# Will this change to a Trainium2 kernel pass its check?

The kernel runs 3 model parts in a row (whispd, granmoe, helium) on the 8 cores of one Trainium2 chip. It is written with Tile and Bass and kept as a source tree under src/, which a build step joins into one file. The check builds it, runs it in the instruction-level simulator with the race detector on, and compares the outputs with a reference. The source before the change passes.

## The change

~~~diff
--- a/src/common/consts.py
+++ b/src/common/consts.py
@@ -4,6 +4,8 @@
 def emit(k):
     t, dve, pool, d = k.t, k.dve, k.pool, k.sem("consts.dve")
     dve.memset(t.ident[:], 0.0)
+    dve.memset(t.seat[0:96], 0.0)
+    dve.memset(t.seat[96:97], 1.0)
     dve.memset(t.mask[:, 0:192], 0.0)
     dve.memset(t.mask[:, 192:288], HIDDEN)
     dve.memset(t.mask_t[:, 0:2, :], 0.0)
@@ -17,7 +19,7 @@
         last = dve.memset(tensor[64:128], value)
     last.then_inc(d, 1)
     wait(k, pool, ("consts.dve", 1))
-    selects = ((t.ident[:], NE, 1, 128), (t.mask[:, 96:192], GE, 1, 96), (t.mask_t[:, 1, :], GE, -1, 96))
+    selects = ((t.ident[:], NE, 1, 128), (t.mask[:, 96:192], GE, 1, 96), (t.mask_t[:, 1, :], GE, -1, 96), (t.seat[0:96], NE, 1, 96))
     for step, (out, op, sign, n) in enumerate(selects):
         wait(k, pool, ("consts.pool", step))
         fill = 1.0 if op == NE else HIDDEN
--- a/src/common/plan.py
+++ b/src/common/plan.py
@@ -2,6 +2,7 @@
 from src.common.kinds import BF16
 PLACES, END = lay("consts", 0, [
     ("ident", [128, 128], BF16),
+    ("seat", [97, 96], BF16),
     ("ones", [1, 192], BF16),
     ("quarter", [1, 96], BF16),
     ("mask", [96, 288], BF16),
--- a/src/schedule.py
+++ b/src/schedule.py
@@ -26,7 +26,9 @@
     k.locate()
     vectors.fetch(k, k.pool, "keys", loads.group(k, "keys"))
     consts.emit(k)
+    consts.below_keys(k, 0, 3)
     vectors.fetch(k, k.pool, "values", loads.group(k, "values"))
+    vectors.fetch(k, k.pool, "out", loads.below_x(k))
     exchange.meet(k)
     for name in ("cross", "mlp"):
         vectors.fetch(k, k.pool, name, loads.group(k, name))
@@ -50,22 +52,24 @@
     norms.turn_in(k)
     cross_kv.product_keys(k, 0, index)
     cross_kv.keys_copied(k, 0)
+    consts.below_keys(k, 3, 8)
     cross_kv.product_values(k, 0, index)
     cross_kv.values_copied(k, 0)
     qkv.queries(k, index)
     qkv.keys(k, index)
-    qkv.values(k, index)
+    cross_kv.turned(k, 1, index)
+    cross_kv.lifted(k, 1)
     self_attn.scores(k)
     self_attn.maxima(k)
-    consts.below_keys(k, 0, 3)
+    consts.below_keys(k, 8, 12)
+    qkv.values(k, index)
     self_attn.rows(k)
     biases.values(k)
     self_attn.shift(k)
-    cross_kv.turned(k, 1, index)
-    cross_kv.lifted(k, 1)
     self_attn.mix(k)
-    warm.spin(k, 8, bank=2)
+    cross_kv.product_keys(k, 1, index)
     self_attn.turned(k)
+    cross_kv.keys_copied(k, 1)
     out_proj.gather(k, "heads", t.mix_t, t.mix_all, ("self.dve", 7))
     source_tiles(k, index)
     out_proj.project(k, "heads", index, "wo", 2, t.mix_all)
@@ -73,32 +77,29 @@
     for i in range(1, 4):
         cross_kv.turned(k, i + 1, index)
         cross_kv.lifted(k, i + 1)
-        cross_kv.product_keys(k, i, index)
-        cross_kv.keys_copied(k, i)
+        if i > 1:
+            cross_kv.product_keys(k, i, index)
+            cross_kv.keys_copied(k, i)
         cross_kv.product_values(k, i, index)
         cross_kv.values_copied(k, i)
-        if i == 1:
-            consts.below_keys(k, 3, 7)
-        if i == 2:
-            out_proj.seed_x(k, index)
     cross_kv.turned(k, 5, index)
     cross_kv.lifted(k, 5)
     cross_kv.piece(k, 0)
-    consts.below_keys(k, 7, 12)
+    out_proj.seed_x(k, index)
+    cross_q.seed(k)
     norms.other_gains(k)
 def cross_attention(k, index):
     t = k.t
     cross_kv.product_keys(k, 4, index)
     cross_kv.product_values(k, 4, index)
-    cross_q.seed(k)
+    cross_kv.product_keys(k, 5, index)
     norms.before_cross(k)
     cross_kv.keys_copied(k, 4)
+    cross_kv.keys_copied(k, 5)
     cross_kv.values_copied(k, 4)
-    cross_kv.product_keys(k, 5, index)
+    cross_kv.product_values(k, 5, index)
+    cross_kv.values_copied(k, 5)
     cross_q.emit(k, index)
-    cross_kv.product_values(k, 5, index)
-    cross_kv.keys_copied(k, 5)
-    cross_kv.values_copied(k, 5)
     cross_kv.piece(k, 1)
     cross_attn.emit(k, lambda: out_proj.seed_bias(k))
     cross_attn.finish(k)
--- a/src/whispd/biases.py
+++ b/src/whispd/biases.py
@@ -15,7 +15,7 @@
         dve.tensor_copy(out=t.k_bias[some, :, heads], in_=by_head[some, :, heads]).then_inc(k.sem("bias.dve"), 1)
 def values(k):
     t, bank = k.t, k.ps[1]
-    wait(k, k.pe, ("vec.values", 48))
+    wait(k, k.pe, ("vec.values", 32))
     for n, first in enumerate((B_CV, B_V)):
         last = row(k.pe, bank[:, 192 * n : 192 * n + 192], t.ones[0:1, 0:128], t.rows[0:1, first : first + 192], opens=n == 0)
     last.then_inc(k.sem("bias.pe"), 1)
--- a/src/whispd/config.py
+++ b/src/whispd/config.py
@@ -3,7 +3,7 @@
 WIDE = E + 1
 TILES = 12
 B_Q, B_K, B_V, B_CQ, B_CK, B_CV = (192 * i for i in range(6))
-B_O, B_CO, B_DOWN, B_UP = (1152 + 768 * i for i in range(4))
+B_CO, B_DOWN, B_UP = (1152 + 768 * i for i in range(3))
 GAIN_A, BIAS_A, GAIN_C, BIAS_C, GAIN_M, BIAS_M = (6 * i for i in range(6))
 SPEC = {
     "whispd_mem": ("core_a", None),
--- a/src/whispd/loads.py
+++ b/src/whispd/loads.py
@@ -2,7 +2,7 @@
 from src.common.vectors import as_row, by_partition
 from src.whispd import config as c
 GAINS = {"g_a": c.GAIN_A, "b_a": c.BIAS_A, "g_c": c.GAIN_C, "b_c": c.BIAS_C, "g_m": c.GAIN_M, "b_m": c.BIAS_M}
-ROWS = {"b_q": c.B_Q, "b_k": c.B_K, "b_v": c.B_V, "b_o": c.B_O, "b_ck": c.B_CK, "b_cv": c.B_CV, "b_cq": c.B_CQ, "b_co": c.B_CO, "b_up": c.B_UP, "b_down": c.B_DOWN}
+ROWS = {"b_q": c.B_Q, "b_k": c.B_K, "b_v": c.B_V, "b_ck": c.B_CK, "b_cv": c.B_CV, "b_cq": c.B_CQ, "b_co": c.B_CO, "b_up": c.B_UP, "b_down": c.B_DOWN}
 def vector(k, name):
     src = k.ins["whispd_" + name]
     if name in GAINS:
@@ -11,12 +11,14 @@
 GROUPS = {
     "gain": ("g_a", "b_a"),
     "keys": ("b_q", "b_ck", "b_k"),
-    "values": ("b_cv", "b_v", "b_o"),
+    "values": ("b_cv", "b_v"),
     "cross": ("g_c", "b_c", "b_cq"),
     "mlp": ("b_co", "g_m", "b_m", "b_up", "b_down"),
 }
 def group(k, name):
     return [vector(k, v) for v in GROUPS[name]]
+def below_x(k):
+    return [(k.t.x[96:97, i, :], as_row(k.ins["whispd_b_o"][:])) for i in range(2)]
 def _rows(k, dst, name, pieces=1, after=(), trickle=False):
     w, src, n = getattr(k.t, dst), k.ins["whispd_" + name].rearrange("(p c) n -> p c n", c=6), 6 // pieces
     return [Load(f"{dst}.{i}", w[:, n * i : n * i + n, :], src[:, n * i : n * i + n, :], after if i == 0 else (), trickle) for i in range(pieces)]
@@ -26,14 +28,15 @@
     down = [Load(f"wdown.{m}", k.t.wdown[:, m, :], down[:, m, :], trickle=True) for m in range(6)]
     mem = [Load(f"mem.{a}", k.t.mem[:, a:b, :], mem[:, a:b, :]) for a, b in ((0, 1), (1, 3), (3, 6))]
     return [
-        Load("x", k.t.x[:], k.ins["whispd_x"].rearrange("(p r) d -> r p d", p=2)),
+        Load("x", k.t.x[0:96], k.ins["whispd_x"].rearrange("(p r) d -> r p d", p=2)),
         mem[0],
         *_rows(k, "wck", "w_ck"),
         *_rows(k, "wcv", "w_cv"),
         *_rows(k, "wq", "w_q"),
         *_rows(k, "wk", "w_k"),
+        mem[1],
         *_rows(k, "wv", "w_v"),
-        *mem[1:],
+        mem[2],
         *_rows(k, "wo", "w_o", 2),
         *_rows(k, "wcq", "w_cq"),
         *_rows(k, "wco", "w_co", 6, trickle=True),
--- a/src/whispd/norms.py
+++ b/src/whispd/norms.py
@@ -6,7 +6,7 @@
 def _of(k, first):
     return k.t.gains[:, first : first + 6]
 def _tiles(k):
-    return [[(k.t.x[:, i, lo : lo + 384], lo, []) for lo in (0, 384)] for i in range(2)]
+    return [[(k.t.x[0:96, i, lo : lo + 384], lo, []) for lo in (0, 384)] for i in range(2)]
 def statistics(k, index):
     need(k, k.dve, index, "x")
     prenorm.statistics(k, "ln_a", _tiles(k))
--- a/src/whispd/out_proj.py
+++ b/src/whispd/out_proj.py
@@ -3,16 +3,14 @@
 from src.common.matmul import chain, row
 from src.common.order import wait
 from src.common.stream import need
-from src.whispd.config import B_CO, B_O, ROWS
+from src.whispd.config import B_CO, ROWS
 HALVES = ((0, 0, 512), (1, 512, 768))
 def seed_x(k, index):
     need(k, k.pe, index, "x")
-    wait(k, k.pe, ("vec.values", 48), ("bias.dve", 3), ("kv.vals", 1))
+    wait(k, k.pe, ("vec.out", 32), ("consts.pool", 4), ("bias.dve", 3), ("kv.vals", 1))
     x = k.t.x[:].rearrange("q p d -> q (p d)")
     for bank, lo, hi in HALVES:
-        out = k.ps[bank][0:ROWS, 0 : hi - lo]
-        chain(k.pe, out, [(k.t.ident[0:ROWS, 0:ROWS], x[:, ds(k.at.pe_half + lo, hi - lo)])], opens=True)
-        row(k.pe, out, k.t.ones[0:1, 0:96], k.t.rows[0:1, B_O + lo : B_O + hi])
+        chain(k.pe, k.ps[bank][0:ROWS, 0 : hi - lo], [(k.t.seat[:], x[:, ds(k.at.pe_half + lo, hi - lo)])], opens=True)
 def seed_bias(k):
     wait(k, k.pe, ("vec.mlp", 80), ("ln_c.dve", 5), ("ln_c.act", 3))
     for bank, lo, hi in HALVES:
--- a/src/whispd/plan.py
+++ b/src/whispd/plan.py
@@ -15,14 +15,14 @@
     ("wdown", [128, 6, 768], BF16),
 ])
 CONSTS, CONSTS_END = lay("consts", shared.END, [
-    ("rows", [1, 4224], BF16),
+    ("rows", [1, 3456], BF16),
     ("gains_in", [128, 36], BF16),
     ("gains", [128, 36], F32),
     ("k_bias", [128, 2, 3], F32),
     ("v_bias", [128, 2, 192], BF16),
 ])
 STATE, STATE_END = lay("state", 0, [
-    ("x", [96, 2, 768], BF16),
+    ("x", [97, 2, 768], BF16),
     ("xn", [96, 2, 768], BF16),
     ("h_t", [128, 6, 192], BF16),
     ("ln_stats", [96, 2, 2, 6], F32),
~~~

## Review

The change moves steps in src/schedule.py and adds a seat tile and a 97-row x. What order does src/schedule.py run in before the change, and which steps stand on each side of the moved ones?

~~~text
$ cat -n src/schedule.py | sed -n '1,80p'
1	from src.common import consts, exchange, stream, tables, vectors, warm
2	from src.common.order import wait
3	from src.granmoe import combine, experts, fold
4	from src.granmoe import loads as granmoe_loads
5	from src.granmoe import tokens as granmoe_tokens
6	from src.helium import attend, cache, output
7	from src.helium import loads as helium_loads
8	from src.helium import qkv as helium_qkv
9	from src.helium import tokens as helium_tokens
10	from src.whispd import biases, cross_attn, cross_kv, cross_q, handover, loads, mlp, norms, out_proj, qkv, self_attn
11	NORM = 18
12	def emit(k):
13	    early, late = granmoe_loads.weights(k)
14	    every = loads.weights(k) + early + helium_loads.caches(k) + late + helium_loads.weights(k)
15	    index = {load.name: i for i, load in enumerate(every)}
16	    enter(k, every)
17	    whispd(k, index)
18	    granmoe(k, index)
19	    helium(k, index)
20	    settle(k)
21	def enter(k, every):
22	    stream.issue(k, every, 0, 1)
23	    vectors.fetch(k, k.sp, "gain", loads.group(k, "gain"))
24	    stream.issue(k, every, 1)
25	    tables.logs(k)
26	    k.locate()
27	    vectors.fetch(k, k.pool, "keys", loads.group(k, "keys"))
28	    consts.emit(k)
29	    vectors.fetch(k, k.pool, "values", loads.group(k, "values"))
30	    exchange.meet(k)
31	    for name in ("cross", "mlp"):
32	        vectors.fetch(k, k.pool, name, loads.group(k, name))
33	    vectors.fetch(k, k.pool, "granmoe", granmoe_loads.vectors(k))
34	    vectors.fetch(k, k.pool, "helium", helium_loads.vectors(k))
35	def whispd(k, index):
36	    self_attention(k, index)
37	    cross_attention(k, index)
38	    feed_forward(k, index)
39	def self_attention(k, index):
40	    t = k.t
41	    wait(k, k.pe, ("consts.pool", 1), ("consts.dve", 2))
42	    warm.spin(k, 30, bank=3)
43	    norms.statistics(k, index)
44	    norms.normalize(k)
45	    cross_kv.turned(k, 0, index)
46	    cross_kv.lifted(k, 0)
47	    norms.first_gains(k)
48	    qkv.seed(k)
49	    biases.keys(k)
50	    norms.turn_in(k)
51	    cross_kv.product_keys(k, 0, index)
52	    cross_kv.keys_copied(k, 0)
53	    cross_kv.product_values(k, 0, index)
54	    cross_kv.values_copied(k, 0)
55	    qkv.queries(k, index)
56	    qkv.keys(k, index)
57	    qkv.values(k, index)
58	    self_attn.scores(k)
59	    self_attn.maxima(k)
60	    consts.below_keys(k, 0, 3)
61	    self_attn.rows(k)
62	    biases.values(k)
63	    self_attn.shift(k)
64	    cross_kv.turned(k, 1, index)
65	    cross_kv.lifted(k, 1)
66	    self_attn.mix(k)
67	    warm.spin(k, 8, bank=2)
68	    self_attn.turned(k)
69	    out_proj.gather(k, "heads", t.mix_t, t.mix_all, ("self.dve", 7))
70	    source_tiles(k, index)
71	    out_proj.project(k, "heads", index, "wo", 2, t.mix_all)
72	def source_tiles(k, index):
73	    for i in range(1, 4):
74	        cross_kv.turned(k, i + 1, index)
75	        cross_kv.lifted(k, i + 1)
76	        cross_kv.product_keys(k, i, index)
77	        cross_kv.keys_copied(k, i)
78	        cross_kv.product_values(k, i, index)
79	        cross_kv.values_copied(k, i)
80	        if i == 1:
~~~

Tile 1 keys were multiplied inside source_tiles and the new order moves them before self_attn.turned. What do consts.emit and below_keys increment and wait on, and what does the new select at step 3 alter?

~~~text
$ cat -n src/common/consts.py | sed -n '1,60p'
1	from src.common.kinds import ADD, FREE, GE, NE
2	from src.common.order import wait
3	HIDDEN = -float(2**100)
4	def emit(k):
5	    t, dve, pool, d = k.t, k.dve, k.pool, k.sem("consts.dve")
6	    dve.memset(t.ident[:], 0.0)
7	    dve.memset(t.mask[:, 0:192], 0.0)
8	    dve.memset(t.mask[:, 192:288], HIDDEN)
9	    dve.memset(t.mask_t[:, 0:2, :], 0.0)
10	    dve.memset(t.mask_t[:, 2, :], HIDDEN).then_inc(d, 1)
11	    dve.memset(t.ones_col[:], 1.0)
12	    dve.memset(t.quarter[:], 0.25)
13	    dve.memset(t.ones[:], 1.0).then_inc(d, 1)
14	    dve.memset(t.values[:, :, :, 64], 1.0)
15	    dve.memset(t.values_c[:, 0:6, 64:208], 1.0)
16	    for tensor, value in ((t.keys, 1.0), (t.queries, 0.0), (t.queries_c, 0.0)):
17	        last = dve.memset(tensor[64:128], value)
18	    last.then_inc(d, 1)
19	    wait(k, pool, ("consts.dve", 1))
20	    selects = ((t.ident[:], NE, 1, 128), (t.mask[:, 96:192], GE, 1, 96), (t.mask_t[:, 1, :], GE, -1, 96))
21	    for step, (out, op, sign, n) in enumerate(selects):
22	        wait(k, pool, ("consts.pool", step))
23	        fill = 1.0 if op == NE else HIDDEN
24	        pool.affine_select(out=out, in_=out, compare_op=op, fill=fill, base=0, pattern=[[-sign, n]], channel_multiplier=sign).then_inc(k.sem("consts.pool"), 1)
25	def below_keys(k, lo, hi):
26	    k.dve.memset(k.t.keys_c[64:128, lo:hi], 1.0).then_inc(k.sem("consts.below"), hi - lo)
27	def emit_folds(k):
28	    t, dve, d = k.t, k.dve, k.sem("consts.dve")
29	    with k.nc.allow_low_precision(reason="sums of one 1 and zeros"):
30	        for out, rows, n in ((t.fold24, 96, 24), (t.fold16, 128, 16), (t.fold3, 24, 3)):
31	            copies = t.ident[0:rows, 0:rows].rearrange("r (c i) -> r i c", i=n)
32	            dve.tensor_reduce(out=out[:], in_=copies, axis=FREE, op=ADD).then_inc(d, 1)
33	        dve.tensor_tensor(out=t.batch[:], in0=t.ident[0:64, 0:24], in1=t.ident[0:64, 32:56], op=ADD).then_inc(d, 1)
~~~

Line 22 of src/common/consts.py waits on consts.pool per step, and line 24 increments it once per select, so the fourth select raises its final count to 4; below_keys adds hi minus lo to consts.below. The lines of src/schedule.py ended inside source_tiles, at i == 1. Which steps follow it in cross_attention and in feed_forward?

~~~text
$ cat -n src/schedule.py | sed -n '80,150p'
80	        if i == 1:
81	            consts.below_keys(k, 3, 7)
82	        if i == 2:
83	            out_proj.seed_x(k, index)
84	    cross_kv.turned(k, 5, index)
85	    cross_kv.lifted(k, 5)
86	    cross_kv.piece(k, 0)
87	    consts.below_keys(k, 7, 12)
88	    norms.other_gains(k)
89	def cross_attention(k, index):
90	    t = k.t
91	    cross_kv.product_keys(k, 4, index)
92	    cross_kv.product_values(k, 4, index)
93	    cross_q.seed(k)
94	    norms.before_cross(k)
95	    cross_kv.keys_copied(k, 4)
96	    cross_kv.values_copied(k, 4)
97	    cross_kv.product_keys(k, 5, index)
98	    cross_q.emit(k, index)
99	    cross_kv.product_values(k, 5, index)
100	    cross_kv.keys_copied(k, 5)
101	    cross_kv.values_copied(k, 5)
102	    cross_kv.piece(k, 1)
103	    cross_attn.emit(k, lambda: out_proj.seed_bias(k))
104	    cross_attn.finish(k)
105	    out_proj.gather(k, "heads2", t.mix_t2, t.mix_all2, ("cross.mix_t", 1))
106	    mlp.seed(k)
107	    warm.spin(k, 36, bank=3)
108	    granmoe_tokens.gain(k)
109	    fold.expert(k, 0, index)
110	    consts.emit_folds(k)
111	    cache.rotation(k)
112	    out_proj.project(k, "heads2", index, "wco", 6, t.mix_all2)
113	def feed_forward(k, index):
114	    warm.spin(k, NORM, bank=3)
115	    norms.before_mlp(k)
116	    tables.gelu(k)
117	    mlp.up(k, index)
118	    mlp.quarter(k)
119	    tables.logs(k)
120	    mlp.down(k, index)
121	    handover.scatter(k)
122	    fold.expert(k, 1, index)
123	    handover.emit(k)
124	def granmoe(k, index):
125	    cache.zeros(k)
126	    exchange.blank_elsewhere(k, k.t.y0_rest, k.t.y1, k.t.y2)
127	    for n in range(3):
128	        cache.keys(k, n, index)
129	    granmoe_tokens.turned(k)
130	    granmoe_tokens.factor(k)
131	    tables.silu(k)
132	    granmoe_tokens.eighth(k)
133	    experts.emit(k, index)
134	    combine.part(k)
135	def helium(k, index):
136	    tables.logs(k)
137	    warm.spin(k, 16, bank=3)
138	    combine.scatter_helium(k)
139	    combine.gather_helium(k)
140	    warm.spin(k, 16, bank=4)
141	    helium_tokens.emit(k)
142	    combine.scattered(k)
143	    helium_qkv.project(k, index)
144	    helium_qkv.rotate(k)
145	    attend.scores(k)
146	    attend.soft(k)
147	    attend.turned(k)
148	    attend.mix(k, index)
149	    combine.output(k)
150	    output.residual(k)
~~~

In src/whispd/cross_kv.py, which PSUM banks and waits do turned, lifted, product_keys, keys_copied, product_values and values_copied use?

~~~text
$ cat -n src/whispd/cross_kv.py | sed -n '1,80p'
1	from src.common import exchange
2	from src.common.matmul import chain
3	from src.common.order import wait
4	from src.common.stream import need
5	from src.common.transpose import turn
6	from src.whispd import biases
7	from src.whispd.config import E, HEADS, WIDE
8	from src.whispd.qkv import pair_and_third
9	OWN = 6
10	PIECES = ((0, 4), (4, 6))
11	KEYS = (6, 5)
12	VALUES = (0, 2, 3, 2, 7, 7)
13	def values(t, i):
14	    return t.values_c[:, i, 0 : HEADS * WIDE].rearrange("p (h e) -> p h e", h=HEADS)
15	def turned(k, i, index):
16	    t = k.t
17	    need(k, k.pe, index, f"mem.{(0, 1, 1, 3, 3, 3)[i]}")
18	    wait(k, k.pe, ("kv.mem_t", i))
19	    turn(k.pe, [(k.pb[7][:, c * 128 : c * 128 + 128], t.mem[:, i, c:768:6]) for c in range(6)], t.ident).then_inc(k.sem("kv.turned"), 1)
20	def lifted(k, i):
21	    t = k.t
22	    wait(k, k.act, ("kv.turned", i + 1), ("kv.pv", max(i - 1, 0)))
23	    k.act.copy(out=t.mem_t[:, i % 2], in_=k.pb[7][:, 0:768].rearrange("p (c r) -> p c r", c=6)).then_inc(k.sem("kv.mem_t"), 1)
24	def product_keys(k, i, index):
25	    t, ps, mem_t = k.t, k.ps[KEYS[i % 2]], k.t.mem_t[:, i % 2]
26	    if i == 0:
27	        need(k, k.pe, index, "wck.0")
28	        wait(k, k.pe, ("bias.dve", 2))
29	    wait(k, k.pe, ("kv.keys", max(2 * i - 2, 0)), ("kv.mem_t", i + 1))
30	    for n, (out, cols) in enumerate(pair_and_third(ps, 128)):
31	        last = chain(k.pe, out, [(t.wck[:, c, cols], mem_t[:, c, :]) for c in range(6)], opens=n == 0)
32	    last.then_inc(k.sem("kv.pk"), 1)
33	def product_values(k, i, index):
34	    t, mem_t = k.t, k.t.mem_t[:, i % 2]
35	    if i == 0:
36	        need(k, k.pe, index, "wcv.0")
37	    wait(k, k.pe, ("kv.vals", 5 if i == 5 else max(i - 1, 0)), ("kv.mem_t", 6 if i == 4 else i + 1))
38	    chain(k.pe, k.ps[VALUES[i]][:, 0:192], [(mem_t[:, c, :], t.wcv[:, c, :]) for c in range(6)], opens=True).then_inc(k.sem("kv.pv"), 1)
39	def keys_copied(k, i):
40	    wait(k, k.dve, ("kv.pk", i + 1), ("bias.dve", 2))
41	    biases.keys_out(k, k.t.keys_c[0:E, i], k.ps[KEYS[i % 2]], 0, 128, k.sem("kv.keys"))
42	def values_copied(k, i):
43	    wait(k, k.act, ("kv.pv", i + 1))
44	    by_head = k.ps[VALUES[i]][:, 0:192].rearrange("r (h e) -> r h e", h=HEADS)
45	    k.act.copy(out=values(k.t, i)[:, :, 0:E], in_=by_head).then_inc(k.sem("kv.vals"), 1)
46	def piece(k, n):
47	    t, (lo, hi) = k.t, PIECES[n]
48	    wait(k, k.pool, ("kv.keys", 2 * hi), ("kv.vals", hi))
49	    flat = lambda ap: ap.rearrange("p i h e -> p (i h e)")
50	    exchange.across_halves(k, f"kv.in{n}", [
51	        (flat(t.keys_c[0:E, OWN + lo : OWN + hi]), flat(t.keys_c[0:E, lo:hi])),
52	        tuple(t.values_c[:, a + lo : a + hi].rearrange("p i w -> p (i w)") for a in (OWN, 0)),
53	    ])
~~~

Moved steps run beside self attention. In src/whispd/self_attn.py, which banks and waits do scores, maxima, rows, shift, mix and turned use?

~~~text
$ cat -n src/whispd/self_attn.py | sed -n '1,80p'
1	from src.common import softmax
2	from src.common.kinds import ds
3	from src.common.matmul import chain
4	from src.common.order import wait
5	from src.common.transpose import turn
6	from src.whispd.config import E, HEADS, ROWS, SCALE, WIDE
7	SHIFTED = (4, 2)
8	def scores(k):
9	    t, ps, pe = k.t, k.ps, k.pe
10	    ident = t.ident[0:ROWS, 0:ROWS]
11	    wait(k, pe, ("consts.pool", 3), ("consts.dve", 3), ("qkv.act", 2), ("qkv.dve", 2))
12	    for bank, heads in ((4, (0, 1)), (2, (2,))):
13	        n = len(heads)
14	        wide = t.mask[:, ds(k.at.pe_mask, 192)].rearrange("q (o r) -> q o r", o=1).broadcast_to([ROWS, n, 192])
15	        chain(pe, ps[bank][0:ROWS, 0 : n * 192].rearrange("q (h r) -> q h r", h=n), [(ident, wide)], opens=True)
16	        for i, h in enumerate(heads):
17	            last = chain(pe, ps[bank][0:ROWS, i * 192 : i * 192 + 192], [(t.queries[:, h, :], t.keys[:, h, :])])
18	        last.then_inc(k.sem("self.pe"), 1)
19	def maxima(k):
20	    t, ps = k.t, k.ps
21	    done, dve = k.sem("self.pe"), k.sem("self.dve")
22	    k.dve.wait_ge(done, 1)
23	    softmax.negated_max(k.dve, t.neg[:, 0:2], ps[4][0:ROWS, 0:384].rearrange("q (h r) -> q h r", h=2)).then_inc(dve, 1)
24	    k.dve.wait_ge(done, 2)
25	    softmax.negated_max(k.dve, t.neg[:, 2:3], ps[2][0:ROWS, 0:192]).then_inc(dve, 1)
26	def rows(k):
27	    t, ps, pe = k.t, k.ps, k.pe
28	    done = k.sem("self.pe")
29	    wait(k, pe, ("self.dve", 2))
30	    for h in range(HEADS):
31	        last = softmax.max_row(pe, ps[5][E : E + 1, h * 96 : h * 96 + 96], t.neg[:, h : h + 1], t.ident)
32	    last.then_inc(done, 1)
33	    k.act.wait_ge(done, 3)
34	    k.act.copy(out=t.queries[E : E + 1], in_=ps[5][E : E + 1, 0:288].rearrange("e (h q) -> e h q", h=3)).then_inc(k.sem("self.act"), 1)
35	def shift(k):
36	    t, ps, pe = k.t, k.ps, k.pe
37	    done = k.sem("self.pe")
38	    strip = t.mask_t[:].rearrange("r j q -> r (j q)")
39	    for j, bank in enumerate(SHIFTED):
40	        hidden = strip[:, ds(k.at.pe_mask + 96 * j, 96)].rearrange("r (o q) -> r o q", o=1).broadcast_to([ROWS, HEADS, 96])
41	        chain(pe, ps[bank][0:ROWS, 0:288].rearrange("r (h q) -> r h q", h=3), [(t.ident[0:ROWS, 0:ROWS], hidden)], opens=True)
42	    wait(k, pe, ("self.act", 1))
43	    for j, bank in enumerate(SHIFTED):
44	        for h in range(HEADS):
45	            last = chain(pe, ps[bank][0:ROWS, h * 96 : h * 96 + 96], [(t.keys[:, h, j * 96 : j * 96 + 96], t.queries[:, h, :])])
46	        last.then_inc(done, 1)
47	        k.act.wait_ge(done, 4 + j)
48	        softmax.weights(k.act, t.probs[:, j, :], ps[bank][0:ROWS, 0:288], SCALE).then_inc(k.sem("self.act"), 1)
49	def mix(k):
50	    t, ps, pe = k.t, k.ps, k.pe
51	    done = k.sem("self.pe")
52	    wait(k, pe, ("qkv.act", 3))
53	    for j in range(2):
54	        wait(k, pe, ("self.act", 2 + j))
55	        for h in range(HEADS):
56	            last = chain(pe, ps[5][0:ROWS, h * WIDE : h * WIDE + WIDE], [(t.probs[:, j, h * 96 : h * 96 + 96], t.values[:, j, h, :])], opens=j == 0 and h == 0)
57	    last.then_inc(done, 1)
58	    wait(k, k.dve, ("self.pe", 6), ("bias.dve", 3))
59	    mixed = ps[5][0:ROWS, 0 : HEADS * WIDE].rearrange("q (h e) -> q h e", h=HEADS)
60	    softmax.divide(k.dve, t.mixed[:].rearrange("q (h e) -> q h e", h=HEADS), mixed, t.inverse[:], k.sem("self.dve"), 2, t.v_bias[0:ROWS, 1, :])
61	def turned(k):
62	    t, done = k.t, k.sem("self.pe")
63	    wait(k, k.pe, ("self.dve", 6))
64	    turn(k.pe, [(k.pb[4][0:32, j * 96 : j * 96 + 96], t.mixed[:, j:192:6]) for j in range(6)], t.ident).then_inc(done, 1)
65	    k.dve.wait_ge(done, 7)
66	    k.dve.tensor_copy(out=t.mix_t[:], in_=k.pb[4][0:32, 0:576]).then_inc(k.sem("self.dve"), 1)
~~~

The wait on vec.values drops to 32 in src/whispd/biases.py. Which banks do the bias rows use, and which semaphore orders them?

~~~text
$ cat -n src/whispd/biases.py | sed -n '1,40p'
1	from src.common.kinds import ADD
2	from src.common.matmul import row
3	from src.common.order import wait
4	from src.whispd.config import B_CK, B_CV, B_K, B_V, E
5	def keys(k):
6	    t, dve, bank = k.t, k.dve, k.ps[6]
7	    for n, first in enumerate((B_CK, B_K)):
8	        for h in range(3):
9	            at, column = E if h == 1 else 0, 3 * n + h
10	            last = row(k.pe, bank[at : at + E, column : column + 1], t.rows[0:1, first + h * E : first + h * E + E], t.ones[0:1, 0:1], opens=column < 2)
11	    last.then_inc(k.sem("bias.pe"), 1)
12	    wait(k, dve, ("bias.pe", 1))
13	    by_head = bank[:, 0:6].rearrange("e (n h) -> e n h", n=2)
14	    for some, heads in ((slice(0, E), slice(0, 3, 2)), (slice(E, 2 * E), slice(1, 2))):
15	        dve.tensor_copy(out=t.k_bias[some, :, heads], in_=by_head[some, :, heads]).then_inc(k.sem("bias.dve"), 1)
16	def values(k):
17	    t, bank = k.t, k.ps[1]
18	    wait(k, k.pe, ("vec.values", 48))
19	    for n, first in enumerate((B_CV, B_V)):
20	        last = row(k.pe, bank[:, 192 * n : 192 * n + 192], t.ones[0:1, 0:128], t.rows[0:1, first : first + 192], opens=n == 0)
21	    last.then_inc(k.sem("bias.pe"), 1)
22	    wait(k, k.dve, ("bias.pe", 2))
23	    k.dve.tensor_copy(out=t.v_bias[:].rearrange("p n v -> p (n v)"), in_=bank[:, 0:384]).then_inc(k.sem("bias.dve"), 1)
24	def keys_out(k, out, bank, n, width, sem):
25	    t, dve = k.t, k.dve
26	    both = bank[0:E, 0 : 2 * width].rearrange("e (h r) -> e h r", h=2)
27	    wide = t.k_bias[0:E, n, 0:3:2].rearrange("e (h o) -> e h o", o=1).broadcast_to([E, 2, width])
28	    dve.tensor_tensor(out=out[:, 0:3:2, :], in0=both, in1=wide, op=ADD).then_inc(sem, 1)
29	    dve.tensor_scalar(out=out[:, 1, :], in0=bank[E : 2 * E, 0:width], scalar1=t.k_bias[E : 2 * E, n, 1:2], scalar2=None, op0=ADD).then_inc(sem, 1)
~~~

product_keys(1) writes bank 5 with no wait for the divide of lines 58 to 60 of src/whispd/self_attn.py that reads bank 5, and product_keys(5) waits for kv.keys 8 ahead of before_cross. Both suspects rest on the meaning of wait. In src/common/order.py, does wait emit a plain semaphore wait on the engine, and does anything else order accesses?

~~~text
$ cat -n src/common/order.py | sed -n '1,60p'
1	def wait(k, engine, *conditions):
2	    for name, count in conditions:
3	        engine.wait_ge(k.sem(name), count)
~~~

order.py emits a plain wait_ge. kv.keys 8 is met by the copies of tiles 0 to 3 (4 tiles, 2 increments each), so product_keys(5) closes no cycle. The bank 5 overwrite stays open. Whether chain itself waits on readers of a bank decides the bank 5 hazard. What do chain and row in src/common/matmul.py emit beyond matrix products?

~~~text
$ cat -n src/common/matmul.py | sed -n '1,40p'
1	def chain(pe, out, pairs, opens=False):
2	    last = None
3	    for i, (lhs_t, rhs) in enumerate(pairs):
4	        last = pe.matmul(out, lhsT=lhs_t, rhs=rhs, start=opens and i == 0, stop=i == len(pairs) - 1, skip_group_check=True)
5	    return last
6	def row(pe, out, ones, bias, opens=False):
7	    return chain(pe, out, [(ones, bias)], opens)
8	def split(width, piece=512):
9	    return [(a, min(width, a + piece)) for a in range(0, width, piece)]
~~~

The new fetch named out sits on pool between the values and the meeting. In src/common/vectors.py, what does fetch issue, on which queue, and what does each transfer add?

~~~text
$ cat -n src/common/vectors.py | sed -n '1,40p'
1	def fetch(k, engine, group, rows):
2	    for out, src in rows:
3	        engine.dma_start(out=out, in_=src).then_inc(k.sem(f"vec.{group}"), 16)
4	def by_partition(vector, chunks):
5	    return vector.rearrange("(p c) -> p c", c=chunks)
6	def as_row(vector):
7	    return vector.rearrange("(o n) -> o n", o=1)
~~~

chain emits no wait. Bank 5 still has no guard against divide. Which operands does divide in src/common/softmax.py read, and when does it increment self.dve?

~~~text
$ cat -n src/common/softmax.py | sed -n '1,50p'
1	from src.common.kinds import ADD, FN, FREE, MAX, MUL
2	def negated_max(dve, out, scores):
3	    return dve.tensor_reduce(out=out, in_=scores, axis=FREE, op=MAX, negate=True)
4	def max_row(pe, out, negated, ident):
5	    rows = negated.shape[0]
6	    return pe.matmul(out, lhsT=negated, rhs=ident[0:rows, 0:rows], start=True, stop=True, skip_group_check=True)
7	def weights(act, out, shifted, scale):
8	    return act.activation(out=out, in_=shifted, func=FN.Exp, scale=scale)
9	def divide(dve, out, mixed, inverse, sem, at, bias):
10	    rows, heads, wide = mixed.shape
11	    e = wide - 1
12	    dve.reciprocal(out=inverse, in_=mixed[:, :, e]).then_inc(sem, 1)
13	    dve.wait_ge(sem, at + 1)
14	    for h in range(heads):
15	        dve.scalar_tensor_tensor(out=out[:, h, :], in0=mixed[:, h, 0:e], scalar=inverse[:, h : h + 1], in1=bias[:, e * h : e * h + e], op0=MUL, op1=ADD).then_inc(sem, 1)
~~~

Tile's own part is open. Where does the source enter Tile, and does it place barriers or critical sections around the body?

~~~text
$ grep -rnE 'tc\.|tile|critical|slab' src
src/main.py:13:def tile_stack_whispd_granmoe_helium_kernel(tc, ins, outs):
src/main.py:14:    nc = tc.nc
src/main.py:15:    slab, banks = arena.slab(nc)
src/main.py:16:    with slab, banks as psum:
src/main.py:18:        with tc.tile_critical(name="stack", no_gpsimd_drain=True):
src/schedule.py:70:    source_tiles(k, index)
src/schedule.py:72:def source_tiles(k, index):
src/common/arena.py:31:def slab(nc):
src/common/arena.py:33:        nc.sbuf_tensor("slab", [128, END - FIRST], mybir.dt.uint8),
src/common/context.py:5:        nc = self.nc = tc.nc
src/common/context.py:13:            self._sems[name] = self.tc.alloc_semaphore(name, fresh=True)
src/common/prenorm.py:5:def statistics(k, name, tiles):
src/common/prenorm.py:7:    for i, tile in enumerate(tiles):
src/common/prenorm.py:8:        for j, (src, _, waits) in enumerate(tile):
src/common/prenorm.py:20:def normalize(k, name, tiles):
src/common/prenorm.py:22:    for i, tile in enumerate(tiles):
src/common/prenorm.py:24:        for src, first, _ in tile:
src/common/prenorm.py:27:def normalize_banks(k, name, tile):
src/common/prenorm.py:29:    (one, _, _), (two, first, _) = tile
src/common/prenorm.py:52:def residual(k, name, tile, gain, bias, bank, out):
src/common/prenorm.py:53:    statistics(k, name, [tile])
src/common/prenorm.py:54:    normalize_banks(k, name, tile)
src/whispd/norms.py:8:def _tiles(k):
src/whispd/norms.py:12:    prenorm.statistics(k, "ln_a", _tiles(k))
src/whispd/norms.py:14:    prenorm.normalize(k, "ln_a", _tiles(k))
src/build.py:197:    target = Path(sys.argv[1]) if len(sys.argv) > 1 else SRC.parent / f"tile_{NAME}.py"
~~~

src/main.py lines 16 to 18 put the body in one tile_critical, likely leaving order to the explicit semaphores, and divide reads the bank twice over: the reciprocal, then the three products. No lines read close the bank 5 hazard.

## Verdict

1. The change adds seat and x row 96, moves fills and qkv.values, and puts product_keys(1) between self_attn.mix and self_attn.turned.
2. Bank 5, weighs most. mix writes ps[5] columns 0 to 194 (3 heads of 65); the vector engine reads them in softmax.divide after self.pe 6. KEYS[1] is 5, so product_keys(1) writes columns 0 to 255 of the same bank. Before, self_attn.turned stood ahead on the tensor engine with its wait for self.dve 6, the end of divide. Now product_keys(1) waits only for kv.keys 0 and kv.mem_t 2, and lifted(1) gave the latter earlier. chain adds no wait. The write and the reads are unordered: it fires.
3. product_keys(5) needs kv.keys 8, given by the copies of tiles 0 to 3, all before before_cross on the vector engine. No cycle.
4. Bank 2: mix waits for self.act 3 ahead of product_values(1). Closed.
5. mem_t: lifted(2) and lifted(3) wait for kv.pv 1 and 2, which follow the keys products. Closed.
6. Counts: vec.values 2 x 16 = 32, vec.out 2 x 16 = 32, consts.pool 4 selects. Closed.

Forecast: data race.

## The check

~~~text
tile_stack_whispd_granmoe_helium.py: 46 modules, 1625 lines
E   concourse.bass_interp.WorkerRaceCondition: Worker process crashed during simulation: 1 (exit code 1), 2 (exit code 1), 3 (exit code 1), 4 (exit code 1), 5 (exit code 1), 6 (exit code 1), 7 (exit code 1), 8 (exit code 1)
E   Worker 1 raised bass_rust.PsumBankConflict: PSUM bank conflict (core 0): DVE READ(banks) and the earlier PE WRITE(banks) both use PSUM bank 5, partitions 0-31, and nothing orders them: the earlier instruction is PE instruction #143 and engine DVE is only synchronized with PE instructions through #140. Two engines may not access one 2048-byte PSUM bank within the same 32-partition quadrant at the same time, reads included and whether or not their bytes overlap (here partitions 0-127 on PE and 0-95 on DVE): the bank is one single-ported RAM per partition and the hardware does not arbitrate. On trn2 the NEFF runs to completion and NRT reports TRAINIUM_NC_ERROR_TYPE_PSUM_COLLISION (NRT_EXEC_COMPLETED_WITH_ERR, code 1004), a colliding read can return corrupted data and a colliding Activation or DVE write is mostly dropped; measured for every pairing of a PE write, an Activation read or write and a DVE read or write in one block, clean across quadrants and across banks. Order the two with a semaphore wait, or put them on different banks. (neuron-cc's scheduler fences such pairs, in a p
E   Prior Instruction I-760 :  PE Matmult out=[dt.float32@banks_set+2560:[[4096, 128], [1, 128]]] in=[dt.bfloat16@timed_kernel/mem_t_141_set+1024:[[1536, 128], [1, 128]], dt.bfloat16@timed_kernel/wck_109_set+384:[[1152, 128], [1, 128]]] start_tensor_calc=False stop_tensor_calc=False tile_size=(128, 128) tile_position=(0, 0)  layer=timed_kernel
E   Current Instruction I-751 : DVE Reciprocal wait:S[bias.dve]>=3 out=[dt.float32@timed_kernel/inverse_130_set:[[3, 96], [1, 3]]] in=[dt.float32@banks_set+2624:[[4096, 96], [65, 3]]]  update:S[self.dve]++1 layer=timed_kernel
E   Prior WRITE AP: PhysicalAccessPattern(ap=[[4096, 128], [1, 128]], offset=2560, dtype=dt.float32, dynamic_ap_info=None, memref='banks', memsetref='banks_set', shape_register=None, bass_ap=None)
E   Current READ AP: PhysicalAccessPattern(ap=[[4096, 96], [65, 3]], offset=2624, dtype=dt.float32, dynamic_ap_info=None, memref='banks', memsetref='banks_set', shape_register=None, bass_ap=None)
E   Prior Instruction Traceback:
E     File "test_sim_stack_whispd_granmoe_helium.py", line 1161, in test_tile_stack_whispd_granmoe_helium
E       _rtest()
E     File "test_sim_stack_whispd_granmoe_helium.py", line 867, in test_tile_stack_whispd_granmoe_helium
E       _ret = tile_stack_whispd_granmoe_helium_kernel(tc, ins, outs)
E     File "src/main.py:19, in tile_stack_whispd_granmoe_helium_kernel
E       schedule__emit(k)
E     File "src/schedule.py:17, in schedule__emit
E       schedule__whispd(k, index)
E     File "src/schedule.py:38, in schedule__whispd
E       schedule__self_attention(k, index)
E     File "src/schedule.py:70, in schedule__self_attention
E       whispd_cross_kv__product_keys(k, 1, index)
E     File "src/whispd/cross_kv.py:31, in whispd_cross_kv__product_keys
E       last = common_matmul__chain(k.pe, out, [(t.wck[:, c, cols], mem_t[:, c, :]) for c in range(6)], opens=n == 0)
E     File "src/common/matmul.py:4, in common_matmul__chain
E       last = pe.matmul(out, lhsT=lhs_t, rhs=rhs, start=opens and i == 0, stop=i == len(pairs) - 1, skip_group_check=True)
E   Current Instruction Traceback:
E     File "test_sim_stack_whispd_granmoe_helium.py", line 1161, in test_tile_stack_whispd_granmoe_helium
E       _rtest()
E     File "test_sim_stack_whispd_granmoe_helium.py", line 867, in test_tile_stack_whispd_granmoe_helium
E       _ret = tile_stack_whispd_granmoe_helium_kernel(tc, ins, outs)
E     File "src/main.py:19, in tile_stack_whispd_granmoe_helium_kernel
E       schedule__emit(k)
E     File "src/schedule.py:17, in schedule__emit
E       schedule__whispd(k, index)
E     File "src/schedule.py:38, in schedule__whispd
E       schedule__self_attention(k, index)
E     File "src/schedule.py:69, in schedule__self_attention
E       whispd_self_attn__mix(k)
E     File "src/whispd/self_attn.py:60, in whispd_self_attn__mix
E       common_softmax__divide(k.dve, t.mixed[:].rearrange("q (h e) -> q h e", h=whispd_config__HEADS), mixed, t.inverse[:], k.sem("self.dve"), 2, t.v_bias[0:whispd_config__ROWS, 1, :])
E     File "src/common/softmax.py:12, in common_softmax__divide
E       dve.reciprocal(out=inverse, in_=mixed[:, :, e]).then_inc(sem, 1)
E   (The other workers' errors are in this exception's `raised`, and on stderr.)
1 failed
~~~

## Finding the cause

The run confirmed it: PE instruction 143 from product_keys(1) and the reciprocal of divide meet on bank 5. Bank 0 looks free from kv.vals 1 until seed_x. Which lines name KEYS or other direct banks in src/whispd?

~~~text
$ grep -rnE 'KEYS\b|HALVES|ps\[|pb\[|bank=' src/whispd
src/whispd/cross_attn.py:15:    bank = k.ps[2 + n % RING]
src/whispd/cross_attn.py:32:    src = k.ps[4][E : E + 1, h * 96 : h * 96 + 96]
src/whispd/cross_attn.py:36:    k.act.copy(out=k.t.queries_c[E : E + 1, h, :], in_=k.ps[4][E : E + 1, h * 96 : h * 96 + 96]).then_inc(k.sem("cross.row"), 1)
src/whispd/cross_attn.py:39:    bank = k.ps[SHIFTED[u % 2]]
src/whispd/cross_attn.py:53:        last = chain(k.pe, k.ps[6][0:ROWS, h * WIDE : h * WIDE + WIDE], [(t.probs_c[:, h, i, :], values(t, i)[:, h, :])], opens=h == 0 and i == 0)
src/whispd/cross_attn.py:62:            warm.spin(k, 4, bank=6)
src/whispd/cross_attn.py:85:    mixed = k.ps[6][0:ROWS, 0 : HEADS * WIDE].rearrange("q (h e) -> q h e", h=HEADS)
src/whispd/cross_attn.py:88:    turn(k.pe, [(k.pb[2][0:32, j * 96 : j * 96 + 96], t.mixed[:, j:192:6]) for j in range(6)], t.ident).then_inc(k.sem("cross.turned"), 1)
src/whispd/cross_attn.py:90:    k.dve.tensor_copy(out=t.mix_t2[:], in_=k.pb[2][0:32, 0:576]).then_inc(k.sem("cross.mix_t"), 1)
src/whispd/cross_q.py:9:    for i, (out, cols) in enumerate(pair_and_third(k.ps[4], 96)):
src/whispd/cross_q.py:12:    t, ps = k.t, k.ps[4]
src/whispd/cross_q.py:21:    k.act.copy(out=t.queries_c[0:E, 0:3:2, :], in_=ps[0:E, 0:192].rearrange("e (h q) -> e h q", h=2)).then_inc(k.sem("cq.act"), 1)
src/whispd/cross_q.py:22:    k.act.copy(out=t.queries_c[0:E, 1, :], in_=ps[E : 2 * E, 0:96]).then_inc(k.sem("cq.act"), 1)
src/whispd/cross_kv.py:11:KEYS = (6, 5)
src/whispd/cross_kv.py:19:    turn(k.pe, [(k.pb[7][:, c * 128 : c * 128 + 128], t.mem[:, i, c:768:6]) for c in range(6)], t.ident).then_inc(k.sem("kv.turned"), 1)
src/whispd/cross_kv.py:23:    k.act.copy(out=t.mem_t[:, i % 2], in_=k.pb[7][:, 0:768].rearrange("p (c r) -> p c r", c=6)).then_inc(k.sem("kv.mem_t"), 1)
src/whispd/cross_kv.py:25:    t, ps, mem_t = k.t, k.ps[KEYS[i % 2]], k.t.mem_t[:, i % 2]
src/whispd/cross_kv.py:38:    chain(k.pe, k.ps[VALUES[i]][:, 0:192], [(mem_t[:, c, :], t.wcv[:, c, :]) for c in range(6)], opens=True).then_inc(k.sem("kv.pv"), 1)
src/whispd/cross_kv.py:41:    biases.keys_out(k, k.t.keys_c[0:E, i], k.ps[KEYS[i % 2]], 0, 128, k.sem("kv.keys"))
src/whispd/cross_kv.py:44:    by_head = k.ps[VALUES[i]][:, 0:192].rearrange("r (h e) -> r h e", h=HEADS)
src/whispd/handover.py:4:from src.whispd.out_proj import HALVES
src/whispd/handover.py:23:    warm.spin(k, 14, bank=4)
src/whispd/handover.py:26:    for bank, lo, hi in HALVES:
src/whispd/handover.py:27:        chain(k.pe, k.ps[2 + bank][0:OWN, 0 : hi - lo], [(t.fold24[:], t.slices[:, lo:hi])], opens=True).then_inc(k.sem("hand.pe"), 1)
src/whispd/handover.py:29:    k.act.copy(out=t.own[:, 0:512], in_=k.ps[2][0:OWN, :]).then_inc(k.sem("hand.act"), 1)
src/whispd/handover.py:31:    k.dve.tensor_copy(out=t.own[:, 512:768], in_=k.ps[3][0:OWN, 0:256]).then_inc(k.sem("hand.dve"), 1)
src/whispd/mlp.py:8:from src.whispd.out_proj import HALVES
src/whispd/mlp.py:13:    for bank, lo, hi in HALVES:
src/whispd/mlp.py:14:        row(k.pe, k.ps[6 + bank][0:ROWS, 0 : hi - lo], t.quarter[0:1, 0:96], t.rows[0:1, B_DOWN + lo : B_DOWN + hi], opens=True)
src/whispd/mlp.py:16:    return k.ps[4 + m // 3][:, m % 3 * 96 : m % 3 * 96 + 96]
src/whispd/mlp.py:31:        k.act.activation(out=t.hid_t[:, 3 * i : 3 * i + 3, :], in_=k.ps[4 + i][:, 0:288].rearrange("f (m q) -> f m q", m=3), func=FN.Gelu_apprx_tanh).then_inc(k.sem("mlp.act"), 1)
src/whispd/mlp.py:34:    for bank, lo, hi in HALVES:
src/whispd/mlp.py:35:        k.act.mul(k.t.quarter_x[:, lo:hi], k.ps[bank][0:ROWS, 0 : hi - lo], 0.25).then_inc(k.sem("mlp.quarter"), 1)
src/whispd/mlp.py:40:    for bank, lo, hi in HALVES:
src/whispd/mlp.py:43:            last = chain(k.pe, k.ps[6 + bank][0:ROWS, 0 : hi - lo], [(t.hid_t[:, m, :], t.wdown[:, m, lo:hi])])
src/whispd/mlp.py:45:    for bank, lo, hi in HALVES:
src/whispd/mlp.py:47:        k.dve.tensor_tensor(out=t.part[:, lo:hi], in0=k.ps[6 + bank][0:ROWS, 0 : hi - lo], in1=t.quarter_x[:, lo:hi], op=ADD).then_inc(k.sem("mlp.part"), 1)
src/whispd/biases.py:6:    t, dve, bank = k.t, k.dve, k.ps[6]
src/whispd/biases.py:17:    t, bank = k.t, k.ps[1]
src/whispd/plan.py:54:OVER_KEYS, _ = lay("state", AT["keys_c"], [
(68 lines in all)
~~~

A patched bank order can leave the later tiles as they are. In src/whispd/cross_attn.py, which banks follow the keys of tiles 4 and 5, and behind which waits?

~~~text
$ cat -n src/whispd/cross_attn.py | sed -n '1,60p'
1	from concourse import mybir
2	from src.common import exchange, softmax, warm
3	from src.common.kinds import FREE
4	from src.common.matmul import chain
5	from src.common.order import wait
6	from src.common.transpose import turn
7	from src.whispd.config import E, HEADS, ROWS, SCALE, TILES, WIDE
8	from src.whispd.cross_kv import values
9	ROUNDS = 3
10	ORDER = ((0, 0), (0, 1), (1, 0), (1, 1), (0, 2), (1, 2), (2, 0), (2, 1), (2, 2))
11	RING = 2
12	SHIFTED = (5, 7)
13	def scores(k, n):
14	    t, (h, j) = k.t, ORDER[n]
15	    bank = k.ps[2 + n % RING]
16	    if n < ORDER.index((0, j)) + 1:
17	        wait(k, k.pe, *(((("cq.act", 2), ("kv.keys", 8), ("consts.below", 12)), (("kv.keys", 12),), ())[j]))
18	        if j:
19	            exchange.landed(k, k.pe, f"kv.in{j - 1}", 2 * exchange.EACH)
20	    if n >= RING:
21	        wait(k, k.pe, ("cross.max", n - RING + 1))
22	    chain(k.pe, bank[0:ROWS, :].rearrange("q (i r) -> q i r", i=4), [(t.queries_c[:, h, :], t.keys_c[:, 4 * j : 4 * j + 4, h, :])], opens=True).then_inc(k.sem("cross.s"), 1)
23	    k.dve.wait_ge(k.sem("cross.s"), n + 1)
24	    at = ROUNDS * h + j
25	    softmax.negated_max(k.dve, t.neg9[:, at : at + 1], bank[0:ROWS, :]).then_inc(k.sem("cross.max"), 1)
26	    if j == ROUNDS - 1:
27	        k.dve.wait_ge(k.sem("cross.max"), n + 1)
28	        k.dve.tensor_reduce(out=t.neg[:, h : h + 1], in_=t.neg9[:, 3 * h : 3 * h + 3], axis=FREE, op=mybir.AluOpType.min).then_inc(k.sem("cross.min"), 1)
29	def max_row(k, h):
30	    t = k.t
31	    wait(k, k.pe, ("cross.min", h + 1), ("cross.row", h))
32	    src = k.ps[4][E : E + 1, h * 96 : h * 96 + 96]
33	    softmax.max_row(k.pe, src, t.neg[:, h : h + 1], t.ident).then_inc(k.sem("cross.r"), 1)
34	def row_copy(k, h):
35	    k.act.wait_ge(k.sem("cross.r"), h + 1)
36	    k.act.copy(out=k.t.queries_c[E : E + 1, h, :], in_=k.ps[4][E : E + 1, h * 96 : h * 96 + 96]).then_inc(k.sem("cross.row"), 1)
37	def shifted(k, h, j):
38	    t, u = k.t, ROUNDS * h + j
39	    bank = k.ps[SHIFTED[u % 2]]
40	    wait(k, k.pe, ("cross.exp", u - 1) if u >= 2 else ("kv.vals", 6))
41	    wait(k, k.pe, ("cross.row", h + 1))
42	    for i in range(4):
43	        last = k.pe.matmul(bank[:, i * 96 : i * 96 + 96], lhsT=t.keys_c[:, 4 * j + i, h, :], rhs=t.queries_c[:, h, :], start=i == 0, stop=True, skip_group_check=True)
44	    last.then_inc(k.sem("cross.st"), 1)
45	    k.act.wait_ge(k.sem("cross.st"), u + 1)
46	    out = t.probs_c[:, h, 4 * j : 4 * j + 4, :]
47	    softmax.weights(k.act, out, bank[:, 0:384].rearrange("r (i q) -> r i q", i=4), SCALE).then_inc(k.sem("cross.exp"), 1)
48	def mix(k, h):
49	    t = k.t
50	    for i in range(TILES):
51	        if i % 4 == 0:
52	            wait(k, k.pe, ("cross.exp", ROUNDS * h + i // 4 + 1))
53	        last = chain(k.pe, k.ps[6][0:ROWS, h * WIDE : h * WIDE + WIDE], [(t.probs_c[:, h, i, :], values(t, i)[:, h, :])], opens=h == 0 and i == 0)
54	    if h == HEADS - 1:
55	        last.then_inc(k.sem("cross.pv"), 1)
56	def emit(k, beside):
57	    for n in range(7):
58	        scores(k, n)
59	        if n == 1:
60	            beside()
~~~

Bank 0 is written in src/whispd by product_values(0), then by seed_x; cross_attn uses banks 2 to 7. product_keys(3) waits for kv.keys 4, the end of tile 1's copy, before seed_x. Does moving tile 1 to bank 0 cure the conflict?

PsumBankConflict on bank 5: the reciprocal of softmax.divide (softmax.py line 12, I-751) reads the columns that mix wrote, while PE instruction 143, a matmul of product_keys(1) (I-760, cross_kv.py line 31), writes the bank. The vector engine is synchronized with PE through 140 only. KEYS[1 % 2] is bank 5, and product_keys(1) waits for kv.keys 0 and kv.mem_t 2, neither of which follows divide. The change moved the call in src/schedule.py ahead of self_attn.turned, whose wait for self.dve 6 had covered all of divide. The patch gives tile 1 bank 0, whose values of tile 0 the scalar engine copied before the exponentials that mix awaited (self.act 3). product_keys(3) then waits for kv.keys 4 before seed_x reopens the bank.

~~~diff
--- a/src/whispd/cross_kv.py
+++ b/src/whispd/cross_kv.py
@@ -8,7 +8,7 @@
 from src.whispd.qkv import pair_and_third
 OWN = 6
 PIECES = ((0, 4), (4, 6))
-KEYS = (6, 5)
+KEYS = (6, 0, 6, 5, 6, 5)
 VALUES = (0, 2, 3, 2, 7, 7)
 def values(t, i):
     return t.values_c[:, i, 0 : HEADS * WIDE].rearrange("p (h e) -> p h e", h=HEADS)
@@ -22,7 +22,7 @@
     wait(k, k.act, ("kv.turned", i + 1), ("kv.pv", max(i - 1, 0)))
     k.act.copy(out=t.mem_t[:, i % 2], in_=k.pb[7][:, 0:768].rearrange("p (c r) -> p c r", c=6)).then_inc(k.sem("kv.mem_t"), 1)
 def product_keys(k, i, index):
-    t, ps, mem_t = k.t, k.ps[KEYS[i % 2]], k.t.mem_t[:, i % 2]
+    t, ps, mem_t = k.t, k.ps[KEYS[i]], k.t.mem_t[:, i % 2]
     if i == 0:
         need(k, k.pe, index, "wck.0")
         wait(k, k.pe, ("bias.dve", 2))
@@ -38,7 +38,7 @@
     chain(k.pe, k.ps[VALUES[i]][:, 0:192], [(mem_t[:, c, :], t.wcv[:, c, :]) for c in range(6)], opens=True).then_inc(k.sem("kv.pv"), 1)
 def keys_copied(k, i):
     wait(k, k.dve, ("kv.pk", i + 1), ("bias.dve", 2))
-    biases.keys_out(k, k.t.keys_c[0:E, i], k.ps[KEYS[i % 2]], 0, 128, k.sem("kv.keys"))
+    biases.keys_out(k, k.t.keys_c[0:E, i], k.ps[KEYS[i]], 0, 128, k.sem("kv.keys"))
 def values_copied(k, i):
     wait(k, k.act, ("kv.pv", i + 1))
     by_head = k.ps[VALUES[i]][:, 0:192].rearrange("r (h e) -> r h e", h=HEADS)
~~~

The kernel likely passes. Tile 1's keys then run beside divide on another bank, and the waits for kv.keys 4 and self.act 3 order bank 0 on both sides. The later kernels in the consts region, not read in full, are the remaining risk.

~~~text
tile_stack_whispd_granmoe_helium.py: 46 modules, 1625 lines
Relative error of output 0 in the simulator: 4.685e-03
Relative error of output 1 in the simulator: 5.063e-03
Relative error of output 2 in the simulator: 6.052e-03
1 passed
~~~

The fix was run again with one part left out at a time (lines of the changed kernel):
- src/whispd/cross_kv.py:11: needed; without it: E   IndexError: tuple index out of range
- src/whispd/cross_kv.py:25: needed; without it: E   concourse.bass_interp.WorkerFailure: Worker process crashed during simulation: 1 (exit code 1), 2 (exit code 1), 3 (exit code 1), 4 (exit code 1), 5 (exit code 1), 6 (exit code 1), 7 (exit code 1)
- src/whispd/cross_kv.py:41: needed; without it: E   concourse.bass_interp.WorkerRaceCondition: Worker process crashed during simulation: 1 (exit code 1), 2 (exit code 1), 3 (exit code 1), 4 (exit code 1), 5 (exit code 1), 6 (exit code 1), 7 (exit c

## Why

In src/schedule.py the change put cross_kv.product_keys(k, 1, index) between self_attn.mix and self_attn.turned. KEYS[1 % 2] in src/whispd/cross_kv.py gave it PSUM bank 5, which softmax.divide reads on the vector engine after mix. The product's waits, kv.keys 0 and kv.mem_t 2, do not follow divide, and turned's wait for self.dve 6 now came later. The run raised PsumBankConflict on bank 5 between the reciprocal of divide and PE instruction 143. With product and copy of tile 1's keys on bank 0, and the call still ahead of turned, the check passed.

In these runs, tile 1's keys product failed on bank 5 ahead of turned's wait for self.dve 6, and held on bank 5 behind that wait or on bank 0 ahead of it.

Read before the verdict: src/schedule.py:1-80, src/common/consts.py:1-60, src/schedule.py:80-150, src/whispd/cross_kv.py:1-80, src/whispd/self_attn.py:1-80, src/whispd/biases.py:1-40, src/common/order.py:1-60, src/common/matmul.py:1-40, src/common/vectors.py:1-40, src/common/softmax.py:1-50.
